# Will this change to a Trainium2 kernel pass its check?

The kernel runs 3 model parts in a row (nomic, lumina, bloom560) on the 8 cores of one Trainium2 chip. It is written with Tile and Bass and kept as a source tree under src/, which a build step joins into one file. The check builds it, runs it in the instruction-level simulator with the race detector on, and compares the outputs with a reference. The source before the change passes.

## The change

~~~diff
--- a/src/common/attn.py
+++ b/src/common/attn.py
@@ -10,17 +10,18 @@
         self.bank, self.free = k.bank, k.free
         self.s_turn = self.t_turn = 0
         self.maxed, self.exped, self.pt_free, self.negm_free = {}, {}, {}, {}
+        self.scores = {i: self.score_steps(i) for i in range(len(items))}
     def score_steps(self, i):
         h, t0, t1 = self.items[i]
         pe, dve = self.l.pe, self.l.dve
         nk = self.kt * 128
         part, negm = self.b["part"][i % 2], self.b["negm"][i % 2]
         chunks = [(c, min(512, nk - c)) for c in range(0, nk, 512)]
-        for t in range(t0, t1):
-            for j, (c, w) in enumerate(chunks):
+        for j, (c, w) in enumerate(chunks):
+            for t in range(t0, t1):
                 bank = self.s_turn % 3
                 self.s_turn += 1
-                pe.wait(self.free[bank])
+                pe.wait(self.free[bank], *(ticket for tile in (t, *range(c // 128, (c + w) // 128)) for ticket in self.k.t["heads"][tile]))
                 done = pe.tick(self.nc.tensor.matmul(self.bank(bank)[:, 0:w], self.b["qT"][:, h, t * 128 : t * 128 + 128], self.b["kT"][:, h, c : c + w], start=True, stop=True))
                 dve.wait(done)
                 self.free[bank] = dve.tick(self.nc.vector.tensor_reduce(part[:, t - t0, j : j + 1], self.bank(bank)[:, 0:w], X, MAX))
@@ -67,10 +68,13 @@
         mixed = self.free[bank] = dve.tick(self.nc.vector.tensor_tensor(self.mix(h, t0, t1), out[:, :, 0:64], recip[:, 0:n].unsqueeze(2).to_broadcast([128, n, 64]), MUL))
         yield
         self.finish(self.items[i], mixed)
+    def start(self, i, n):
+        for _ in range(n):
+            next(self.scores[i])
     def run(self, ready):
         n, pe = len(self.items), self.l.pe
         pe.wait(*ready)
-        for _ in self.score_steps(0):
+        for _ in self.scores[0]:
             warm(self.k, 5, 1)
         scores = self.begin_scores(1)
         self.max_rows(0)
@@ -93,7 +97,7 @@
         for _ in self.value_steps(n - 1):
             pass
     def begin_scores(self, i):
-        scores = self.score_steps(i) if i < len(self.items) else iter(())
+        scores = self.scores.get(i, iter(()))
         for _ in range(3):
             next(scores, None)
         return scores
--- a/src/lumina/attend.py
+++ b/src/lumina/attend.py
@@ -1,9 +1,9 @@
 from src.common.attn import Attention
 from src.lumina.config import ITEMS, KT
-def run(k):
+def attention(k):
     first, last = k.at("l_mixA"), k.at("l_mixB")
     mix = lambda h, t0, t1: first[:, t0:t1, 64 * h : 64 * h + 64] if h < 2 else last[:, t0:t1, :]
     before = [i for i in ITEMS if i[0] < 2][-1]
-    finish = lambda item, mixed: k.section.finish(k.pool, [first], mixed) if item == before else None
-    Attention(k, "l", ITEMS, KT, mix, finish).run([*k.t["heads"], k.t["zeroed"]])
+    finish = lambda item, mixed: k.section.finish(k.dve, [first], mixed) if item == before else None
+    return Attention(k, "l", ITEMS, KT, mix, finish)
 
--- a/src/lumina/qkv.py
+++ b/src/lumina/qkv.py
@@ -35,14 +35,18 @@
         [done, scale, k.t.get(f"l_rot_free{i}"), pool.now], nc.gpsimd.tensor_tensor, rot[:], a[:], rs[:].unsqueeze(2).to_broadcast([128, 6, 64]), MUL)
 def transpose_heads(k, t):
     i = t % 2
-    k.t[f"l_rot_free{i}"], k.t["heads"] = heads.transpose(k, k.at(f"l_rot{i}"), True, t, 4 + i, k.t[f"l_rot{t}"])
-def run(k, arrived):
+    k.t[f"l_rot_free{i}"], k.t["heads"][t] = heads.transpose(k, k.at(f"l_rot{i}"), True, t, 4 + i, k.t[f"l_rot{t}"])
+def run(k, arrived, attention):
+    k.t["heads"] = {}
     k.pe.wait(k.t["l_w"], k.t["l_bias"], k.t["l_ones"])
     for t in range(KT + 2):
         if t < KT:
             project_tile(k, t)
             if t == 0:
                 arrived()
+        if t == KT + 1:
+            attention.start(0, 2)
+            attention.start(1, 1)
         if t > 1:
             transpose_heads(k, t - 2)
         if t < KT:
--- a/src/nomic/attend.py
+++ b/src/nomic/attend.py
@@ -1,10 +1,10 @@
 from src.common.attn import Attention
 from src.common.names import BF
 from src.nomic.config import HEADS, ITEMS, KT
-def run(k):
+def attention(k):
     mix = lambda h, t0, t1: k.at("n_mix")[:, t0:t1, 64 * h : 64 * h + 64]
     finish = lambda item, mixed: pack(k, range(*item[1:]), mixed) if item[0] == HEADS - 1 else None
-    Attention(k, "n", ITEMS, KT, mix, finish).run([*k.t["heads"], k.t["ones"], k.t["zeroed"]])
+    return Attention(k, "n", ITEMS, KT, mix, finish)
 def pack(k, tiles, ready):
     nc, pe, dve = k.nc, k.pe, k.dve
     send = k.at("n_send")[:].rearrange("p s (u j) -> p u s j", u=2)
--- a/src/nomic/qkv.py
+++ b/src/nomic/qkv.py
@@ -45,8 +45,7 @@
     k.t[f"n_rot{t}"] = k.t[f"n_raw_free{i}"] = done
 def transpose_heads(k, t):
     i = t % 2
-    k.t[f"n_rot_free{i}"], done = heads.transpose(k, k.at(f"n_rot{i}"), t < QT, t, 6 + i, k.t[f"n_rot{t}"])
-    k.t["heads"] = done
+    k.t[f"n_rot_free{i}"], k.t["heads"][t] = heads.transpose(k, k.at(f"n_rot{i}"), t < QT, t, 6 + i, k.t[f"n_rot{t}"])
 def transpose_own(k):
     nc, pe, act = k.nc, k.pe, k.act
     own, ownT = k.at("n_own"), k.at("n_ownT")
@@ -59,6 +58,7 @@
         k.free[b] = act.do([pe.tick(inst)], nc.scalar.copy, ownT[:, :, i * 80 : i * 80 + 80], ps)
 def run(k, first, last):
     nc, dve, turned = k.nc, k.dve, 0
+    k.t["heads"] = {}
     for t in range(KT + 1):
         while turned < min(t + 1 + AHEAD[min(t, len(AHEAD) - 1)], KT):
             transpose_x(k, turned)
--- a/src/schedule.py
+++ b/src/schedule.py
@@ -28,8 +28,9 @@
         k.stream.feed()
         l_inputs.load(k)
         warm(k, 7, 10)
-        qkv.run(k, lambda: mod.silu(k, 6), lambda: consts.table(k, 4))
-        attend.run(k)
+        attention = attend.attention(k)
+        qkv.run(k, lambda: mod.silu(k, 6), lambda: (consts.table(k, 4), attention.start(0, 2)))
+        attention.run([k.t["ones"], k.t["zeroed"]])
     ex.send("n_mix", k.at("n_send")[:])
     with section(k, "modulation"):
         mod.product(k, 5)
@@ -49,15 +50,16 @@
         cache.keys(k, 0)
     store_own_y0(k)
 def lumina(k, ex):
-    with section(k, "lumina_qkv"):
-        l_qkv.run(k, lambda: k.stream.go("b_qk", k.pe.now))
-    ex.send_to_first("y0", k.at("n_y0")[:].rearrange("p h c -> p (h c)"), lambda: store_y0(k, ex))
-    ex.next_group()
     with section(k, "lumina_attention", k.dve):
+        attention = l_attend.attention(k)
+        l_qkv.run(k, lambda: k.stream.go("b_qk", k.pe.now), attention)
+        k.section.finish(k.pool, [k.at("l_zs"), k.at("l_w")], k.pe.now)
         setup.load(k)
         setup.constants(k)
         cache.load_values(k)
-        l_attend.run(k)
+        attention.run([k.t["zeroed"]])
+    ex.send_to_first("y0", k.at("n_y0")[:].rearrange("p h c -> p (h c)"), lambda: store_y0(k, ex))
+    ex.next_group()
     ex.send("mixA", k.at("l_mixA")[:])
     ex.send("mixB", k.at("l_mixB")[:])
     with section(k, "lumina_oproj"):
~~~

## Review

The change lets attention scores start before all heads are transposed, in both models. This look asks what the unchanged Attention class does with banks, waits and score generators in src/common/attn.py.

~~~text
$ cat -n src/common/attn.py | sed -n '1,80p'
1	from src.common.names import EXP, MAX, MUL, X
2	from src.common.warm import warm
3	class Attention:
4	    def __init__(self, k, prefix, items, kt, mix, finish):
5	        self.items, self.mix, self.finish = items, mix, finish
6	        self.nc, self.k, self.l, self.kt = k.nc, k, k, kt
7	        self.b = {n: k.at(n) for n in ("qT", "kT", "v")}
8	        for n in ("part", "negm", "recip", f"{prefix}_pT"):
9	            self.b[n[-2:] if n[-2:] == "pT" else n] = [k.at(f"{n}{i}") for i in range(2)]
10	        self.bank, self.free = k.bank, k.free
11	        self.s_turn = self.t_turn = 0
12	        self.maxed, self.exped, self.pt_free, self.negm_free = {}, {}, {}, {}
13	    def score_steps(self, i):
14	        h, t0, t1 = self.items[i]
15	        pe, dve = self.l.pe, self.l.dve
16	        nk = self.kt * 128
17	        part, negm = self.b["part"][i % 2], self.b["negm"][i % 2]
18	        chunks = [(c, min(512, nk - c)) for c in range(0, nk, 512)]
19	        for t in range(t0, t1):
20	            for j, (c, w) in enumerate(chunks):
21	                bank = self.s_turn % 3
22	                self.s_turn += 1
23	                pe.wait(self.free[bank])
24	                done = pe.tick(self.nc.tensor.matmul(self.bank(bank)[:, 0:w], self.b["qT"][:, h, t * 128 : t * 128 + 128], self.b["kT"][:, h, c : c + w], start=True, stop=True))
25	                dve.wait(done)
26	                self.free[bank] = dve.tick(self.nc.vector.tensor_reduce(part[:, t - t0, j : j + 1], self.bank(bank)[:, 0:w], X, MAX))
27	                yield
28	        dve.wait(dve.now, self.negm_free.get(i % 2))
29	        self.maxed[i] = dve.tick(self.nc.vector.tensor_reduce(negm[:, 0 : t1 - t0], part[:, 0 : t1 - t0, 0 : len(chunks)], X, MAX, negate=True))
30	    def max_rows(self, i):
31	        h, t0, t1 = self.items[i]
32	        pe, act = self.l.pe, self.l.act
33	        bank = 3 + self.t_turn % 3
34	        self.t_turn += 1
35	        pe.wait(self.free[bank], self.maxed[i])
36	        for t in range(t0, t1):
37	            done = pe.tick(self.nc.tensor.matmul(self.bank(bank)[64:65, (t - t0) * 128 : (t - t0) * 128 + 128], self.b["negm"][i % 2][:, t - t0 : t - t0 + 1], self.k.ident, start=True, stop=True))
38	        self.negm_free[i % 2] = done
39	        act.wait(done)
40	        self.free[bank] = self.rows = act.tick(self.nc.scalar.copy(self.b["qT"][64:65, h, t0 * 128 : t1 * 128], self.bank(bank)[64:65, 0 : (t1 - t0) * 128]))
41	    def exp_step(self, i, b):
42	        h, t0, t1 = self.items[i]
43	        pe, act = self.l.pe, self.l.act
44	        w = (t1 - t0) * 128
45	        bank = 3 + self.t_turn % 3
46	        self.t_turn += 1
47	        pe.wait(self.free[bank])
48	        done = pe.tick(self.nc.tensor.matmul(self.bank(bank)[:, 0:w], self.b["kT"][:, h, b * 128 : b * 128 + 128], self.b["qT"][:, h, t0 * 128 : t1 * 128], start=True, stop=True))
49	        act.wait(done, self.pt_free.get(i % 2) if b == 0 else None)
50	        self.exped[i] = self.free[bank] = act.tick(self.nc.scalar.activation(self.b["pT"][i % 2][:, b, 0:w], self.bank(bank)[:, 0:w], EXP, scale=0.125))
51	    def value_steps(self, i):
52	        h, t0, t1 = self.items[i]
53	        pe, dve, n = self.l.pe, self.l.dve, t1 - t0
54	        bank = 6 + i % 2
55	        out = self.bank(bank)[:, 0 : n * 65].rearrange("p (t e) -> p t e", t=n)
56	        pe.wait(self.free[bank], self.exped[i])
57	        for t in range(n):
58	            for b in range(self.kt):
59	                inst = self.nc.tensor.matmul(out[:, t, :], self.b["pT"][i % 2][:, b, t * 128 : t * 128 + 128], self.b["v"][:, b, h, :], start=b == 0, stop=b == self.kt - 1)
60	            if t == n - 1:
61	                self.pt_free[i % 2] = done = pe.tick(inst)
62	            yield
63	        recip = self.b["recip"][i % 2]
64	        dve.wait(done)
65	        got = dve.tick(self.nc.vector.reciprocal(recip[:, 0:n], out[:, :, 64]))
66	        dve.wait(got)
67	        mixed = self.free[bank] = dve.tick(self.nc.vector.tensor_tensor(self.mix(h, t0, t1), out[:, :, 0:64], recip[:, 0:n].unsqueeze(2).to_broadcast([128, n, 64]), MUL))
68	        yield
69	        self.finish(self.items[i], mixed)
70	    def run(self, ready):
71	        n, pe = len(self.items), self.l.pe
72	        pe.wait(*ready)
73	        for _ in self.score_steps(0):
74	            warm(self.k, 5, 1)
75	        scores = self.begin_scores(1)
76	        self.max_rows(0)
77	        for i in range(n):
78	            values = self.value_steps(i - 1) if i else iter(())
79	            pe.wait(self.rows)
80	            for b in range(self.kt):
~~~

The class puts scores in banks 0 to 2, and the old run waited on a ready list before any score. This look asks in what order src/schedule.py runs the sections before the change.

~~~text
$ cat -n src/schedule.py | sed -n '1,80p'
1	from src.bloom import attend as b_attend
2	from src.bloom import cache, final, setup
3	from src.bloom import ffn as b_ffn
4	from src.common import consts, heads
5	from src.common.arena import SLAB
6	from src.common.core import Core
7	from src.common.exchange import Exchange
8	from src.common.names import BF
9	from src.common.plan import BEHIND_H2, BEHIND_OPROJ, BEHIND_SCORES, loads, whole
10	from src.common.section import section
11	from src.common.warm import warm
12	from src.lumina import attend as l_attend
13	from src.lumina import ffn as l_ffn
14	from src.lumina import fold, mod, z
15	from src.lumina import inputs as l_inputs
16	from src.lumina import oproj as l_oproj
17	from src.lumina import qkv as l_qkv
18	from src.lumina.config import PARTS
19	from src.nomic import attend, ffn, inputs, oproj, output, qkv
20	def nomic(k, ex):
21	    with section(k, "nomic_attention"):
22	        inputs.load_weights(k)
23	        inputs.load(k)
24	        consts.fill(k)
25	        consts.load(k)
26	        heads.fill(k)
27	        fold.fill(k)
28	        k.stream.feed()
29	        l_inputs.load(k)
30	        warm(k, 7, 10)
31	        qkv.run(k, lambda: mod.silu(k, 6), lambda: consts.table(k, 4))
32	        attend.run(k)
33	    ex.send("n_mix", k.at("n_send")[:])
34	    with section(k, "modulation"):
35	        mod.product(k, 5)
36	    ex.send("mod", k.at("l_own")[:])
37	    with section(k, "nomic_tail"):
38	        k.nc.scalar.preload_act_table_set(k.EXP_LN)
39	        heads.clear_max(k)
40	        l_inputs.tables(k)
41	        warm(k, 7, 2)
42	        oproj.run(k)
43	        ffn.run(k)
44	        z.run(k)
45	    ex.send("z", k.at("l_z")[:].rearrange("p b c -> p (b c)"))
46	    with section(k, "nomic_rows"):
47	        fold.split_bias(k)
48	        output.run(k)
49	        cache.keys(k, 0)
50	    store_own_y0(k)
51	def lumina(k, ex):
52	    with section(k, "lumina_qkv"):
53	        l_qkv.run(k, lambda: k.stream.go("b_qk", k.pe.now))
54	    ex.send_to_first("y0", k.at("n_y0")[:].rearrange("p h c -> p (h c)"), lambda: store_y0(k, ex))
55	    ex.next_group()
56	    with section(k, "lumina_attention", k.dve):
57	        setup.load(k)
58	        setup.constants(k)
59	        cache.load_values(k)
60	        l_attend.run(k)
61	    ex.send("mixA", k.at("l_mixA")[:])
62	    ex.send("mixB", k.at("l_mixB")[:])
63	    with section(k, "lumina_oproj"):
64	        l_oproj.run(k)
65	    for q in range(len(PARTS)):
66	        with section(k, f"lumina_h{q}"):
67	            l_oproj.part(k, q)
68	        if q < 2:
69	            send_h(k, ex, q)
70	    ex.send("x16", k.at("b_x16")[:].rearrange("p b t -> p (b t)"))
71	    with section(k, "lumina_wait"):
72	        k.nc.scalar.preload_act_table_set(k.EXP_TANH)
73	        k.stream.open(BEHIND_OPROJ, k.pe.now)
74	        warm(k, 4, 16)
75	def send_h(k, ex, q):
76	    ex.send(f"h2_{q}", k.at(f"l_h{q}")[:].rearrange("p b j -> p (b j)"))
77	def after(n, side):
78	    for _ in range(n):
79	        yield
80	    yield from side
~~~

The schedule showed heads.fill before the nomic projections and heads.clear_max in nomic_tail, with lumina_qkv and lumina_attention as separate sections. Which lines in src/common/heads.py fill, clear and transpose, and on which tickets do they return?

~~~text
$ grep -rnE '.*' src/common/heads.py
1:def fill(k):
2:    nc, dve, pool = k.nc, k.dve, k.pool
3:    dve.do([], nc.vector.memset, k.at("qT")[64:128, :, :], 0.0)
4:    zeroed = dve.do([], nc.vector.memset, k.at("kT")[64:128, :, :], 0.0)
5:    pool.do([zeroed, pool.now], nc.gpsimd.memset, k.at("kT")[64:65, :, :], 1.0)
6:    k.t["ones"] = pool.do([pool.now], nc.gpsimd.memset, k.at("v")[:, :, :, 64:65], 1.0)
7:    k.t["zeroed"] = zeroed
8:def clear_max(k):
9:    k.t["zeroed"] = k.pool.do([k.pe.now, k.pool.now], k.nc.gpsimd.memset, k.at("qT")[64:65, :, :], 0.0)
10:def transpose(k, rot, both, t, bank, ready):
11:    nc, pe, cols = k.nc, k.pe, slice(t * 128, t * 128 + 128)
12:    ps = k.bank(bank, rot.dtype)[:, 0:384].rearrange("p (h c) -> p h c", h=3)
13:    pe.wait(ready, k.free[bank])
14:    if both:
15:        for h in range(3):
16:            inst = nc.tensor.transpose(ps[:, h, :], rot[:, 2 * h : 2 * h + 2, :].rearrange("p n e -> p (n e)"), k.ident)
17:        copies = ((k.at("kT")[0:64, :, cols], ps[0:64]), (k.at("qT")[0:64, :, cols], ps[64:128]))
18:    else:
19:        nc.tensor.transpose(ps[:, 0, :], rot[:, 0:2, :].rearrange("p n e -> p (n e)"), k.ident)
20:        inst = nc.tensor.transpose(ps[0:64, 1, :], rot[:, 2, :], k.ident)
21:        copies = ((k.at("kT")[0:64, 0::2, cols], ps[0:64, 0:2]), (k.at("kT")[0:64, 1, cols], ps[64:128, 0]))
22:    done = pe.tick(inst)
23:    first = k.dve.do([done], nc.vector.tensor_copy, *copies[0])
24:    k.free[bank] = last = k.act.do([done, first], nc.scalar.copy, *copies[1])
25:    return done, (first, last)
~~~

Heads.py lines 3, 4 and 9 zero qT and kT rows on DVE and Pool, and line 25 returns, beside a PE ticket, the pair of DVE and ACT tickets. Hazards so far: a lost wait on zeroed and ones, and bank sharing. On which engines and tickets does src/lumina/qkv.py write rot tiles, v and banks?

~~~text
$ cat -n src/lumina/qkv.py | sed -n '1,60p'
1	from src.common import heads
2	from src.common.names import ADD, EXP, LN, MUL, SQUARE, X
3	from src.common.rotary import rotate
4	from src.lumina.config import EPS, HEADS, KT
5	def project_tile(k, t):
6	    nc, pe, act = k.nc, k.pe, k.act
7	    b0, w = 2 * (t % 2), k.at("l_w")
8	    both = k.bank(b0, n=2)
9	    pe.wait(k.free[b0], k.free[b0 + 1])
10	    for n in range(2):
11	        cols, out = slice(288 * n, 288 * n + 288), both[:, 224 + 288 * n : 512 + 288 * n]
12	        nc.tensor.matmul(out, k.at("l_ones")[:], k.at("l_bias")[:, cols], start=True, stop=False)
13	        for i in range(6):
14	            inst = nc.tensor.matmul(out, k.at("l_zs")[:, t, i * 128 : i * 128 + 128], w[:, i, cols], start=False, stop=i == 5)
15	    done = pe.tick(inst)
16	    i = t % 2
17	    kq = both[:, 224:608].rearrange("p (n h e) -> p n h e", n=2, e=64)
18	    mixed = lambda ap: ap.rearrange("p (h n) e -> p n h e", n=2)
19	    act.wait(done, k.t.get(f"l_ss_free{i}"), k.t.get(f"l_raw_free{i}"))
20	    k.t[f"l_sq{t}"] = act.tick(nc.scalar.activation(mixed(k.at(f"l_sqh{i}")[:]), kq, SQUARE))
21	    k.t[f"l_raw{t}"] = act.tick(nc.scalar.copy(mixed(k.at(f"l_raw{i}")[:]), kq))
22	    k.free[b0] = k.free[b0 + 1] = act.tick(nc.scalar.copy(k.at("v")[:, t, :, 0:64], both[:, 608:800].rearrange("p (h e) -> p h e", h=HEADS)))
23	def rotate_tile(k, t):
24	    nc, act, dve, pool, i = k.nc, k.act, k.dve, k.pool, t % 2
25	    ss, ln, rs = k.at(f"l_ss{i}"), k.at(f"l_lnh{i}"), k.at(f"l_rs{i}")
26	    k.t[f"l_ss_free{i}"] = summed = dve.do([k.t[f"l_sq{t}"]], nc.vector.tensor_reduce, ss[:], k.at(f"l_sqh{i}")[:], X, ADD)
27	    done = act.do([summed], nc.scalar.activation, ln[:], ss[:], LN, scale=1.0 / 64, bias=k.eps[EPS])
28	    scale = act.do([done, k.t.get(f"l_rs_free{i}")], nc.scalar.activation, rs[:], ln[:], EXP, scale=-0.5)
29	    raw, a, b = (k.at(f"l_{name}{i}")[:].rearrange("p (h n) e -> p h n e", n=2) for name in ("raw", "ra", "rb"))
30	    cos, sin = (k.at("l_tabs")[:, n, :, t, :].unsqueeze(1).to_broadcast([128, 3, 2, 64]) for n in range(2))
31	    done = rotate(k, raw, a, b, a, cos, sin, k.t[f"l_raw{t}"], k.t.get(f"l_rs_free{i}"))
32	    k.t[f"l_raw_free{i}"] = done
33	    a, rot = k.at(f"l_ra{i}"), k.at(f"l_rot{i}")
34	    k.t[f"l_rot{t}"] = k.t[f"l_rs_free{i}"] = pool.do(
35	        [done, scale, k.t.get(f"l_rot_free{i}"), pool.now], nc.gpsimd.tensor_tensor, rot[:], a[:], rs[:].unsqueeze(2).to_broadcast([128, 6, 64]), MUL)
36	def transpose_heads(k, t):
37	    i = t % 2
38	    k.t[f"l_rot_free{i}"], k.t["heads"] = heads.transpose(k, k.at(f"l_rot{i}"), True, t, 4 + i, k.t[f"l_rot{t}"])
39	def run(k, arrived):
40	    k.pe.wait(k.t["l_w"], k.t["l_bias"], k.t["l_ones"])
41	    for t in range(KT + 2):
42	        if t < KT:
43	            project_tile(k, t)
44	            if t == 0:
45	                arrived()
46	        if t > 1:
47	            transpose_heads(k, t - 2)
48	        if t < KT:
49	            rotate_tile(k, t)
~~~

The diff starts nomic scores from a callback of nomic qkv.run and adds a heads dictionary there. In what order does src/nomic/qkv.py run project, rotate, transpose and the callback, and with which banks?

~~~text
$ cat -n src/nomic/qkv.py | sed -n '1,80p'
1	from src.common import heads
2	from src.common.names import BF, MUL
3	from src.common.rotary import rotate
4	from src.nomic.config import HEADS, KB, KT, QT
5	AHEAD = (1, 1, 2, 2, 3)
6	def transpose_x(k, t):
7	    nc, pe = k.nc, k.pe
8	    x, xT = k.at("n_x0" if t < 5 else "n_x1"), k.at("n_xT")
9	    b = 4 + t % 2
10	    ps = k.bank(b, BF)[:, 0 : KB * 128].rearrange("p (b c) -> p b c", b=KB)
11	    pe.wait(k.t["n_x"][t], k.free[b])
12	    for i in range(KB):
13	        inst = nc.tensor.transpose(ps[:, i, :], x[:, t % 5, i::KB], k.ident)
14	    done = pe.tick(inst)
15	    lane, copy = (k.act, nc.scalar.copy) if t % 3 == 2 else (k.dve, nc.vector.tensor_copy)
16	    lane.wait(done)
17	    k.free[b] = k.t[f"n_xT{t}"] = lane.tick(copy(xT[:, :, t * 128 : t * 128 + 128], ps))
18	def project_tile(k, t):
19	    nc, pe, act = k.nc, k.pe, k.act
20	    b0, w = 2 * (t % 2), k.at("n_w")
21	    both = k.bank(b0, n=2)
22	    pe.wait(k.t[f"n_xT{t}"], k.free[b0], k.free[b0 + 1])
23	    for i in range(KB):
24	        lhsT = k.at("n_xT")[:, i, t * 128 : t * 128 + 128]
25	        inst = nc.tensor.matmul(both[:, 0:384], lhsT, w[:, 0:2, i, :], start=i == 0, stop=i == KB - 1)
26	        if t < QT:
27	            inst = nc.tensor.matmul(both[:, 512:704], lhsT, w[:, 2, i, :], start=i == 0, stop=i == KB - 1)
28	    done = pe.tick(inst)
29	    raw, i = k.at(f"n_raw{t % 2}"), t % 2
30	    act.wait(done, k.t.get(f"n_raw_free{i}"))
31	    if t < QT:
32	        src = both.rearrange("p (n c) -> p n c", n=2)[:, :, 0:192].rearrange("p n (h e) -> p n h e", e=64)
33	        k.t[f"n_raw{t}"] = act.tick(nc.scalar.copy(raw[:].rearrange("p (h n) e -> p n h e", n=2), src))
34	    else:
35	        k.t[f"n_raw{t}"] = act.tick(nc.scalar.copy(raw[:, 0:3, :], both[:, 0:192].rearrange("p (h e) -> p h e", e=64)))
36	    v = act.tick(nc.scalar.copy(k.at("v")[:, t, :, 0:64], both[:, 192:384].rearrange("p (h e) -> p h e", h=HEADS)))
37	    k.free[b0] = k.free[b0 + 1] = v
38	def rotate_tile(k, t):
39	    i, n = t % 2, 2 if t < QT else 1
40	    raw, b, rot = (k.at(f"n_{name}{i}")[:, 0 : 3 * n, :].rearrange("p (h n) e -> p h n e", n=n) for name in ("raw", "rb", "rot"))
41	    cos = k.at("n_cos")[:, t, :].unsqueeze(1).unsqueeze(1).to_broadcast([128, 3 * n, 2, 32])
42	    sin = k.at("n_sin")[:, t, :, :].rearrange("p two i -> p (two i)").unsqueeze(1).unsqueeze(1).to_broadcast([128, 3, n, 64])
43	    k.dve.wait(k.t.get(f"n_rot_free{i}"))
44	    done = rotate(k, raw, rot, b, rot, cos, sin, k.t[f"n_raw{t}"], None)
45	    k.t[f"n_rot{t}"] = k.t[f"n_raw_free{i}"] = done
46	def transpose_heads(k, t):
47	    i = t % 2
48	    k.t[f"n_rot_free{i}"], done = heads.transpose(k, k.at(f"n_rot{i}"), t < QT, t, 6 + i, k.t[f"n_rot{t}"])
49	    k.t["heads"] = done
50	def transpose_own(k):
51	    nc, pe, act = k.nc, k.pe, k.act
52	    own, ownT = k.at("n_own"), k.at("n_ownT")
53	    for i in range(2):
54	        b = 4 + i
55	        ps = k.bank(b, BF)[:, 0 : KB * 80].rearrange("p (b c) -> p b c", b=KB)
56	        pe.wait(k.t["n_own"], k.free[b])
57	        for j in range(KB):
58	            inst = nc.tensor.transpose(ps[:, j, :], own[:, i, j * 128 : j * 128 + 128], k.ident[0:80, 0:80])
59	        k.free[b] = act.do([pe.tick(inst)], nc.scalar.copy, ownT[:, :, i * 80 : i * 80 + 80], ps)
60	def run(k, first, last):
61	    nc, dve, turned = k.nc, k.dve, 0
62	    for t in range(KT + 1):
63	        while turned < min(t + 1 + AHEAD[min(t, len(AHEAD) - 1)], KT):
64	            transpose_x(k, turned)
65	            turned += 1
66	        if t == 0:
67	            first()
68	            k.pe.wait(k.t["n_w"])
69	        if t < KT:
70	            project_tile(k, t)
71	        else:
72	            transpose_own(k)
73	            last()
74	        if t:
75	            transpose_heads(k, t - 1)
76	        if t in (0, 5):
77	            signed, raw = k.at("n_sin")[:, t : t + 5], k.at("n_sinr")[:, t : t + 5, :]
78	            dve.do([k.t["n_tab"][t // 5]], nc.vector.tensor_scalar, signed[:, :, 0, :], raw, -1.0, None, MUL)
79	            dve.wait(dve.do([], nc.vector.tensor_copy, signed[:, :, 1, :], raw))
80	        if t < KT:
~~~

transpose_own (line 54) and lumina transpose_heads (4 + i) both copy out of bank 5, where run also warms. Does src/common/warm.py wait for free of that bank?

~~~text
$ grep -rnE '.*' src/common/warm.py
1:def warm(k, bank, n):
2:    rhs = k.ones.unsqueeze(1).to_broadcast([128, 4, 128])
3:    k.pe.wait(k.t["const"], k.free[bank])
4:    for _ in range(n):
5:        inst = k.nc.tensor.matmul(k.bank(bank), k.ones, rhs, start=True, stop=True)
6:    k.pe.tick(inst)
~~~

Nomic rot tickets come from rotate in src/common/rotary.py, and heads.fill line 5 sets kT row 64 on Pool. Does rotate pass through Pool, so that the rot ticket orders the early scores behind that memset?

~~~text
$ grep -rnE '.*' src/common/rotary.py
1:from src.common.names import ADD, MUL
2:def rotate(k, x, a, b, out, cos, sin, ready, free):
3:    nc, dve = k.nc, k.dve
4:    halves = lambda ap: [ap[:, :, :, 0:32], ap[:, :, :, 32:64]]
5:    dve.wait(ready)
6:    if cos.shape[3] == 64:
7:        dve.tick(nc.vector.tensor_tensor(a, x, cos, MUL))
8:    else:
9:        wide = lambda ap: ap.rearrange("p h n (two i) -> p (h n) two i", two=2)
10:        dve.tick(nc.vector.tensor_tensor(wide(a), wide(x), cos, MUL))
11:    for to, other, s in zip(halves(b), reversed(halves(x)), halves(sin)):
12:        done = dve.tick(nc.vector.tensor_tensor(to, other, s, MUL))
13:    dve.wait(done, free)
14:    flat = lambda ap: ap.rearrange("p h n e -> p (h n e)")
15:    return dve.tick(nc.vector.tensor_tensor(flat(out), flat(a), flat(b), ADD))
~~~

Warm.py line 3 waits free of bank 5, which closes that hazard. Rotary.py lines 5 to 15 run on DVE, so nomic rot tickets do not pass Pool, while heads.py line 5 sets kT row 64 on Pool. Do fill, load or table in src/common/consts.py make PE wait for a later Pool tick?

~~~text
$ cat -n src/common/consts.py | sed -n '1,60p'
1	from concourse import mybir
2	from src.common.lanes import Load
3	VECTORS = (
4	    ("lumina_cond", 12), ("nomic_g_a", 6), ("nomic_b_a", 6), ("nomic_g_m", 6), ("nomic_b_m", 6), ("lumina_b_mod", 9),
5	    ("bloom560_g_a", 8), ("bloom560_b_a", 8), ("bloom560_g_m", 8), ("bloom560_b_m", 8),
6	    ("bloom560_b_o", 8), ("bloom560_b_down", 8), ("bloom560_b_up", 4), ("bloom560_b_q", 1), ("bloom560_b_k", 1),
7	)
8	ROWS = sum(n for _, n in VECTORS)
9	FIRST = {name: (sum(n for _, n in VECTORS[:i]), n) for i, (name, n) in enumerate(VECTORS)}
10	def vec(k, name):
11	    first, n = FIRST[name]
12	    return k.at("table")[:, first : first + n]
13	def fill(k):
14	    nc, pool = k.nc, k.pool
15	    ident = k.at("ident")[:]
16	    zero = pool.tick(nc.gpsimd.memset(ident, 0.0))
17	    pool.tick(nc.gpsimd.memset(k.at("ones")[:], 1.0))
18	    for i, eps in enumerate((1e-5, 1e-6, -0.5)):
19	        pool.tick(nc.gpsimd.memset(k.at("eps")[:, i : i + 1], eps))
20	    pool.wait(zero)
21	    k.t["const"] = pool.tick(nc.gpsimd.affine_select(out=ident, in_=ident, compare_op=mybir.AluOpType.not_equal, fill=1.0, base=0, pattern=[[-1, 128]], channel_multiplier=1))
22	def load(k):
23	    sem, cond = Load(k.tc, "vectors"), Load(k.tc, "cond")
24	    for name, n in VECTORS:
25	        src, first = k.ins[name], FIRST[name][0]
26	        src = src[0, :] if len(src.shape) == 2 else src[:]
27	        lane = cond if name == "lumina_cond" else sem
28	        k.t["cond" if lane is cond else "rows"] = lane.tick(k.nc.gpsimd.dma_start(k.at("rows")[first : first + n, :], src.rearrange("(n p) -> n p", p=128)))
29	def table(k, bank):
30	    nc, pe, dve = k.nc, k.pe, k.dve
31	    ps = k.bank(bank, dtype=k.at("rows").dtype)[:, 0:ROWS]
32	    pe.wait(k.t["rows"], k.t["cond"], k.t["const"], k.free[bank])
33	    dve.wait(pe.tick(nc.tensor.transpose(ps, k.at("rows")[0:ROWS, :], k.ident[0:ROWS, 0:ROWS])))
34	    k.free[bank] = k.t["table"] = dve.tick(nc.vector.tensor_copy(k.at("table")[:, 0:ROWS], ps))
~~~

PE may also meet Pool through the first callback, mod.silu, or through inputs. Which lines of src name the Pool lane or gpsimd, and in which tickets do they end?

~~~text
$ grep -rnE 'pool|gpsimd' src
src/bloom/norm.py:14:    r = n.rstd_by_pool()
src/bloom/setup.py:9:    nc, pool, bias = k.nc, k.pool, k.at("b_bias")
src/bloom/setup.py:10:    k.t["b_dist"] = pool.do([pool.now], nc.gpsimd.iota, bias[:].rearrange("p (j n) -> p j n", j=4), [[-1, 4], [-4, 128]], base=S, channel_multiplier=0, allow_small_or_imprecise_dtypes=True)
src/bloom/setup.py:11:    k.t["b_zero"] = pool.do([pool.now], nc.gpsimd.memset, k.at("b_qbd")[:], 0.0)
src/schedule.py:93:        k.section.finish(k.pool, [k.at("b_part0")], k.dve.now)
src/schedule.py:135:            k.section.finish(k.pool, [k.at(sent)], k.dve.now)
src/common/norm.py:45:    def rstd_by_pool(self):
src/common/norm.py:48:        return k.pool.do([moved, k.pool.now], k.nc.gpsimd.tensor_tensor, self.r, self.ln, k.at("eps")[:, 2:3].to_broadcast([128, self.width]), POW)
src/common/section.py:18:    k.section, lane = s, by = Section(k), by or k.pool
src/common/section.py:21:        lane.wait(k.pe.now, k.act.now, k.dve.now, k.pool.now)
src/common/core.py:12:        self.pe, self.act, self.dve, self.pool, self.sp = (
src/common/core.py:13:            Lane(tc, e, n) for e, n in ((nc.tensor, "pe"), (nc.scalar, "act"), (nc.vector, "dve"), (nc.gpsimd, "pool"), (nc.sync, "sp"))
src/common/consts.py:14:    nc, pool = k.nc, k.pool
src/common/consts.py:16:    zero = pool.tick(nc.gpsimd.memset(ident, 0.0))
src/common/consts.py:17:    pool.tick(nc.gpsimd.memset(k.at("ones")[:], 1.0))
src/common/consts.py:19:        pool.tick(nc.gpsimd.memset(k.at("eps")[:, i : i + 1], eps))
src/common/consts.py:20:    pool.wait(zero)
src/common/consts.py:21:    k.t["const"] = pool.tick(nc.gpsimd.affine_select(out=ident, in_=ident, compare_op=mybir.AluOpType.not_equal, fill=1.0, base=0, pattern=[[-1, 128]], channel_multiplier=1))
src/common/consts.py:28:        k.t["cond" if lane is cond else "rows"] = lane.tick(k.nc.gpsimd.dma_start(k.at("rows")[first : first + n, :], src.rearrange("(n p) -> n p", p=128)))
src/common/heads.py:2:    nc, dve, pool = k.nc, k.dve, k.pool
src/common/heads.py:5:    pool.do([zeroed, pool.now], nc.gpsimd.memset, k.at("kT")[64:65, :, :], 1.0)
src/common/heads.py:6:    k.t["ones"] = pool.do([pool.now], nc.gpsimd.memset, k.at("v")[:, :, :, 64:65], 1.0)
src/common/heads.py:9:    k.t["zeroed"] = k.pool.do([k.pe.now, k.pool.now], k.nc.gpsimd.memset, k.at("qT")[64:65, :, :], 0.0)
src/nomic/oproj.py:35:        k.t["n_res"] = k.pool.do([*k.t["n_xb"].values(), k.pool.now], nc.gpsimd.tensor_scalar, x[:, b, :], norm.c[:, b, :], gain[:, b : b + 1], None, MUL)
src/lumina/fold.py:4:    pool, nc = k.pool, k.nc
src/lumina/fold.py:6:        pool.do([pool.now], nc.gpsimd.memset, k.at(name)[:], 0.0)
src/lumina/fold.py:8:        k.t["l_ones"] = pool.do([pool.now], nc.gpsimd.memset, k.at("l_ones")[row : row + 1, :], 1.0)
src/lumina/ffn.py:58:    k.section.finish(k.pool, [k.at(f"l_part{q % 2}")], act.now)
src/lumina/attend.py:7:    finish = lambda item, mixed: k.section.finish(k.pool, [first], mixed) if item == before else None
src/lumina/qkv.py:24:    nc, act, dve, pool, i = k.nc, k.act, k.dve, k.pool, t % 2
src/lumina/qkv.py:34:    k.t[f"l_rot{t}"] = k.t[f"l_rs_free{i}"] = pool.do(
src/lumina/qkv.py:35:        [done, scale, k.t.get(f"l_rot_free{i}"), pool.now], nc.gpsimd.tensor_tensor, rot[:], a[:], rs[:].unsqueeze(2).to_broadcast([128, 6, 64]), MUL)
~~~

Consts.table line 32 makes PE wait for const, set before heads.fill, and for DMA tickets that start before it. Open hazard: kT row 64 and the early nomic scores. Where do tickets ones, zeroed, l_ones and const get waited for?

~~~text
$ grep -rnE 't\["(ones|zeroed|l_ones|const|l_bias|n_x|n_w|n_own|n_tab)"\]' src
src/bloom/setup.py:15:    picked = dve.do([k.t["const"]], nc.vector.tensor_copy, sel[:].rearrange("p (b h) -> p b h", b=16), k.ident[0:2, 0:2].unsqueeze(1).to_broadcast([2, 16, 2]))
src/common/warm.py:3:    k.pe.wait(k.t["const"], k.free[bank])
src/common/consts.py:21:    k.t["const"] = pool.tick(nc.gpsimd.affine_select(out=ident, in_=ident, compare_op=mybir.AluOpType.not_equal, fill=1.0, base=0, pattern=[[-1, 128]], channel_multiplier=1))
src/common/consts.py:32:    pe.wait(k.t["rows"], k.t["cond"], k.t["const"], k.free[bank])
src/common/heads.py:6:    k.t["ones"] = pool.do([pool.now], nc.gpsimd.memset, k.at("v")[:, :, :, 64:65], 1.0)
src/common/heads.py:7:    k.t["zeroed"] = zeroed
src/common/heads.py:9:    k.t["zeroed"] = k.pool.do([k.pe.now, k.pool.now], k.nc.gpsimd.memset, k.at("qT")[64:65, :, :], 0.0)
src/nomic/inputs.py:14:        k.t["n_w"] = sem.tick(k.nc.scalar.dma_start(k.at("n_w")[:, i], k.ins[f"nomic_w_{name}"].rearrange("(p b) c -> p b c", b=6)))
src/nomic/inputs.py:19:    k.t["n_x"], k.t["n_tab"] = {}, {}
src/nomic/inputs.py:24:                k.t["n_x"][5 * i + t] = ticket
src/nomic/inputs.py:30:        k.t["n_own"] = sem.tick(nc.sync.dma_start(own[64:80, i, :], x[bass.ds(pid * 16 + 128 * i, 16), :]))
src/nomic/inputs.py:35:        k.t["n_tab"][i] = load_rows(k.nc.sync, sem, dst, k.ins[f"nomic_{name}"], h, [(0, 4), (4, 5)])
src/nomic/attend.py:7:    Attention(k, "n", ITEMS, KT, mix, finish).run([*k.t["heads"], k.t["ones"], k.t["zeroed"]])
src/nomic/qkv.py:11:    pe.wait(k.t["n_x"][t], k.free[b])
src/nomic/qkv.py:56:        pe.wait(k.t["n_own"], k.free[b])
src/nomic/qkv.py:68:            k.pe.wait(k.t["n_w"])
src/nomic/qkv.py:78:            dve.do([k.t["n_tab"][t // 5]], nc.vector.tensor_scalar, signed[:, :, 0, :], raw, -1.0, None, MUL)
src/lumina/mod.py:6:    done = k.pe.do([k.t["cond"], k.t["const"], k.free[bank]], nc.tensor.transpose, cond, k.at("rows")[0:12, :], k.ident[0:12, 0:12])
src/lumina/fold.py:8:        k.t["l_ones"] = pool.do([pool.now], nc.gpsimd.memset, k.at("l_ones")[row : row + 1, :], 1.0)
src/lumina/fold.py:33:    k.t["l_bias"] = pe.tick(inst)
src/lumina/fold.py:35:    nc, act, dve, done = k.nc, k.act, k.dve, k.t["l_bias"]
src/lumina/fold.py:43:        done_high = act.do([done, k.t["l_ones"]], nc.scalar.copy, high, ps)
src/lumina/fold.py:44:        k.free[6 + n] = k.t["l_bias"] = dve.do([done_high], nc.vector.tensor_tensor, low, ps, high, SUB)
src/lumina/attend.py:8:    Attention(k, "l", ITEMS, KT, mix, finish).run([*k.t["heads"], k.t["zeroed"]])
src/lumina/qkv.py:40:    k.pe.wait(k.t["l_w"], k.t["l_bias"], k.t["l_ones"])
~~~

Line 32 of src/common/consts.py and lines 5 to 15 of src/common/rotary.py gave PE no Pool tick after heads.fill. Do the input loads, which PE waits for by n_x, n_w and n_own, stand behind Pool in src/nomic/inputs.py?

~~~text
$ cat -n src/nomic/inputs.py | sed -n '1,50p'
1	from concourse import bass
2	from src.common.lanes import Load
3	def load_rows(engine, sem, dst, src, h, tiles):
4	    for t0, t1 in tiles:
5	        if t0 < 4:
6	            rows = src[bass.ds(h * 512 + 256, 512), :].rearrange("(p t) c -> p t c", t=4)
7	            ticket = sem.tick(engine.dma_start(dst[:, t0:t1, :], rows[:, t0:t1, :]))
8	        else:
9	            ticket = sem.tick(engine.dma_start(dst[:, 4, :], src[bass.ds(h * 128, 128), :]))
10	    return ticket
11	def load_weights(k):
12	    sem = Load(k.tc, "n_w")
13	    for i, name in enumerate("kvq"):
14	        k.t["n_w"] = sem.tick(k.nc.scalar.dma_start(k.at("n_w")[:, i], k.ins[f"nomic_w_{name}"].rearrange("(p b) c -> p b c", b=6)))
15	def load(k):
16	    nc, x = k.nc, k.ins["nomic_x"]
17	    pid = nc.sync.partition_id()
18	    h = pid // 4
19	    k.t["n_x"], k.t["n_tab"] = {}, {}
20	    for i, hh in enumerate((h, 1 - h)):
21	        for t0, t1 in ((0, 1), (1, 2), (2, 3), (3, 4), (4, 5)) if i == 0 else ((0, 2), (2, 4), (4, 5)):
22	            ticket = load_rows(nc.sync, Load(k.tc, f"n_x{i}{t0}"), k.at(f"n_x{i}"), x, hh, [(t0, t1)])
23	            for t in range(t0, t1):
24	                k.t["n_x"][5 * i + t] = ticket
25	            if t1 == 2:
26	                load_tables(k, i, hh)
27	    own, sem = k.at("n_own"), Load(k.tc, "n_own")
28	    for i in range(2):
29	        sem.tick(nc.sync.dma_start(own[0:64, i, :], x[bass.ds(pid * 64 + (256 + 512 * i), 64), :]))
30	        k.t["n_own"] = sem.tick(nc.sync.dma_start(own[64:80, i, :], x[bass.ds(pid * 16 + 128 * i, 16), :]))
31	def load_tables(k, i, h):
32	    sem = Load(k.tc, f"n_tab{i}")
33	    for name in ("cos", "sin"):
34	        dst = k.at("n_cos" if name == "cos" else "n_sinr")[:, 5 * i : 5 * i + 5, :]
35	        k.t["n_tab"][i] = load_rows(k.nc.sync, sem, dst, k.ins[f"nomic_{name}"], h, [(0, 4), (4, 5)])
~~~

The lost wait on the ones ticket is the hazard that the read lines leave unguarded. Does the check report it as a data race?

## Verdict

1. The change starts nomic scores in the last callback of qkv.run (lines 71 to 75) and lumina scores before the last transposes, and merges two lumina sections.
2. Nomic before: run waited on heads, ones and zeroed before any score (attn.py line 72). Now start issues score matmuls that wait for free banks and heads tickets.
3. Each score matmul reads kT row 64, which heads.py line 5 sets to 1.0 on Pool; DVE zeroes it first. The DVE heads tickets follow those DVE memsets, not the Pool one. Nomic rot tickets are DVE (rotary.py lines 5 to 15). PE's Pool ticket is const (consts.py line 21, waited in warm.py line 3, consts.py line 32 and mod.py line 6), ticked before heads.fill. The ones wait comes after start. Nothing read orders Pool's memset before PE's read, although it is likely early in time.
4. Lumina: rot is on Pool (qkv.py line 34), later than clear_max, and transpose makes PE wait for it: closed.
5. Bank 5: warm.py line 3 waits free: closed. Banks 0 to 2 wait free.
6. Result, by step 3: data race.

Forecast: data race.

## The check

~~~text
tile_stack_nomic_lumina_bloom560.py: 45 modules, 1772 lines
E   concourse.bass_interp.WorkerRaceCondition: Worker process crashed during simulation: 1 (exit code 1), 2 (exit code 1), 3 (exit code 1), 4 (exit code 1), 5 (exit code 1), 6 (exit code 1), 7 (exit code 1), 8 (exit code 1)
E   Worker 1 raised bass_rust.RaceCondition: Single-core race (core 0)
E   READ(timed_kernel/kT_165) without proper synchronization with prior op WRITE(timed_kernel/kT_165) which is Pool instruction #27, but this READ is only synchronized with Pool instructions through #11.
E   Prior Instruction I-169 :  PL Memset wait:S[pool]>=6 out=[dt.bfloat16@timed_kernel/kT_165_set+245760:[[3840, 1], [1, 3840]]] mode=Const constant=16256  update:S[pool]++1 layer=timed_kernel
E   Current Instruction I-682 :  PE Matmult out=[dt.float32@banks0_set:[[1024, 128], [1, 512]]] in=[dt.bfloat16@timed_kernel/kT_165_set:[[3840, 128], [1, 512]], dt.bfloat16@timed_kernel/qT_163_set:[[3072, 128], [1, 128]]] start_tensor_calc=True stop_tensor_calc=True tile_size=(128, 128) tile_position=(0, 0)  update:S[pe]++1 layer=timed_kernel
E   Prior WRITE AP: PhysicalAccessPattern(ap=[[3840, 1], [1, 3840]], offset=245760, dtype=dt.bfloat16, dynamic_ap_info=None, memref='timed_kernel/kT_165', memsetref='timed_kernel/kT_165_set', shape_register=None, bass_ap=None)
E   Current READ AP: PhysicalAccessPattern(ap=[[3840, 128], [1, 512]], offset=0, dtype=dt.bfloat16, dynamic_ap_info=None, memref='timed_kernel/kT_165', memsetref='timed_kernel/kT_165_set', shape_register=None, bass_ap=None)
E   Shadow view of prior WRITE:179
E   Shadow view of current READ:392
E   Prior Instruction Traceback:
E     File "test_sim_stack_nomic_lumina_bloom560.py", line 1161, in test_tile_stack_nomic_lumina_bloom560
E       _rtest()
E     File "test_sim_stack_nomic_lumina_bloom560.py", line 867, in test_tile_stack_nomic_lumina_bloom560
E       _ret = tile_stack_nomic_lumina_bloom560_kernel(tc, ins, outs)
E     File "src/main.py:8, in tile_stack_nomic_lumina_bloom560_kernel
E       schedule__run(tc, ins, outs)
E     File "src/schedule.py:171, in schedule__run
E       schedule__nomic(k, ex)
E     File "src/schedule.py:26, in schedule__nomic
E       common_heads__fill(k)
E     File "src/common/heads.py:5, in common_heads__fill
E       pool.do([zeroed, pool.now], nc.gpsimd.memset, k.at("kT")[64:65, :, :], 1.0)
E     File "src/common/lanes.py:17, in do
E       return self.tick(call(*args, **kw))
E   Current Instruction Traceback:
E     File "test_sim_stack_nomic_lumina_bloom560.py", line 1161, in test_tile_stack_nomic_lumina_bloom560
E       _rtest()
E     File "test_sim_stack_nomic_lumina_bloom560.py", line 867, in test_tile_stack_nomic_lumina_bloom560
E       _ret = tile_stack_nomic_lumina_bloom560_kernel(tc, ins, outs)
E     File "src/main.py:8, in tile_stack_nomic_lumina_bloom560_kernel
E       schedule__run(tc, ins, outs)
E     File "src/schedule.py:171, in schedule__run
E       schedule__nomic(k, ex)
E     File "src/schedule.py:32, in schedule__nomic
E       nomic_qkv__run(k, lambda: lumina_mod__silu(k, 6), lambda: (common_consts__table(k, 4), attention.start(0, 2)))
E     File "src/nomic/qkv.py:73, in nomic_qkv__run
E       last()
E     File "src/schedule.py:32, in <lambda>
E       nomic_qkv__run(k, lambda: lumina_mod__silu(k, 6), lambda: (common_consts__table(k, 4), attention.start(0, 2)))
E     File "src/common/attn.py:73, in start
...
E     File "src/common/attn.py:25, in score_steps
E       done = pe.tick(self.nc.tensor.matmul(self.bank(bank)[:, 0:w], self.b["qT"][:, h, t * 128 : t * 128 + 128], self.b["kT"][:, h, c : c + w], start=True, stop=True))
E   caused by RuntimeError: in instruction I-682: OpDebugInfo(OpDebugInfoData { op_name: None, tensorizer_id: None, filename: Some("tile_stack_nomic_lumina_bloom560.py"), lineno: Some(900), bass_funcname: Some("common_attn__Attention.score_steps"), kernel_name: Some("test_tile_stack_nomic_lumina_bloom560:timed_kernel"), 
E   (The other workers' errors are in this exception's `raised`, and on stderr.)
1 failed
~~~

## Finding the cause

The check answers yes: a single-core race on kT, raised for PE's matmul in score_steps against the Pool memset of src/common/heads.py line 5. The message leaves the rest unjudged, since the run ended in the nomic part. Does the kernel pass once PE waits for the ones ticket before the early scores?

The message names the PE matmul of score_steps (attn.py line 25), called through start from src/schedule.py line 32. It reads kT on 128 partitions, while PE is synchronized with Pool only through instruction #11. The write is Pool instruction #27, the memset of kT row 64 at src/common/heads.py line 5. Nomic rot and heads tickets come from DVE and ACT, and the pair added to pe.wait in score_steps carries just these. The old run waited for k.t["ones"], a Pool tick set one line after that memset (heads.py line 6), before any score. The change leaves this wait in attention.run, but its added attention.start(0, 2) in the callback issues two matmuls ahead of it. A wait for ones between consts.table and start restores the order.

~~~diff
--- a/src/schedule.py
+++ b/src/schedule.py
@@ -29,7 +29,7 @@
         l_inputs.load(k)
         warm(k, 7, 10)
         attention = attend.attention(k)
-        qkv.run(k, lambda: mod.silu(k, 6), lambda: (consts.table(k, 4), attention.start(0, 2)))
+        qkv.run(k, lambda: mod.silu(k, 6), lambda: (consts.table(k, 4), k.pe.wait(k.t["ones"]), attention.start(0, 2)))
         attention.run([k.t["ones"], k.t["zeroed"]])
     ex.send("n_mix", k.at("n_send")[:])
     with section(k, "modulation"):
~~~

The race on kT row 64 should go away, since the ones ticket is ticked on Pool after that memset. The kernel likely passes; the merged lumina section is left open.

~~~text
tile_stack_nomic_lumina_bloom560.py: 45 modules, 1772 lines
Relative error of output 0 in the simulator: 3.199e-03
Relative error of output 1 in the simulator: 3.838e-03
Relative error of output 2 in the simulator: 6.006e-03
1 passed
~~~

## Why

In the changed kernel, attention.start(0, 2) in the callback at line 32 of src/schedule.py issues two nomic score matmuls before attention.run waits for k.t["ones"]. Each reads kT on 128 partitions, including row 64, which a Pool memset sets at line 5 of src/common/heads.py. The heads tickets added to pe.wait come from DVE and ACT. The check raised RaceCondition on kT: PE's read was synchronized with Pool only through instruction #11, while the memset is #27. The sole edit put a PE wait for k.t["ones"], ticked on Pool after that memset, before start, and the check passed.

In these runs, the nomic scores held where PE waited for the ones ticket before them, as in the source before the change and the repaired version, and a race was raised where the first two came ahead of that wait.

Read before the verdict: src/common/attn.py:1-80, src/schedule.py:1-80, src/lumina/qkv.py:1-60, src/nomic/qkv.py:1-80, src/common/consts.py:1-60, src/nomic/inputs.py:1-50.
